# Will this change to a Trainium2 kernel pass its check?

The kernel runs 3 model parts in a row (nemotron, olmoe, olmo) on the 8 cores of one Trainium2 chip. It is written with Tile and Bass and kept as a source tree under src/, which a build step joins into one file. The check builds it, runs it in the instruction-level simulator with the race detector on, and compares the outputs with a reference. The source before the change passes.

## The change

~~~diff
--- a/src/schedule.py
+++ b/src/schedule.py
@@ -80,4 +80,33 @@
         o_out.run(kit, o)
         o_mlp.run(kit, o, x)
         o_finish.run(kit, o)
+        bench(kit)
+def bench(kit):
+    from_ = kit.ins["olmo_w_down"]
+    gate = kit.ins["olmo_w_gate"]
+    nc, stream = kit.nc, kit.stream
+    x = from_.rearrange("(a p) c -> p a c", p=128)
+    y = from_.rearrange("(p a) c -> p (a c)", p=128)
+    g = kit.ins["olmoe_w_gate"].rearrange("e k c -> (e k) c").rearrange("(a p) c -> p a c", p=128)
+    g2 = kit.ins["olmoe_w_gate"].rearrange("e k c -> (e k) c").rearrange("(b p a) c -> b p (a c)", p=128, a=8)
+    u = gate.rearrange("(a p) c -> p a c", p=128)
+    kinds = []
+    kinds.append([(x[:, 0:8, c * 512 : c * 512 + 512], (8, 512)) for c in range(4)])
+    kinds.append([(x[:, 2 * c : 2 * c + 2, :], (2, 2048)) for c in range(4)])
+    kinds.append([(y[:, 4096 * c : 4096 * c + 4096], (4096,)) for c in range(4)])
+    kinds.append([(g[:, 8 * c : 8 * c + 8, :], (8, 512)) for c in range(4)])
+    kinds.append([(g2[c], (4096,)) for c in range(4)])
+    kinds.append([(u[:, 4 * c : 4 * c + 4, :], (4, 1024)) for c in range(4)])
+    for n, loads in enumerate(kinds):
+        with kit.sections(f"bench{n}") as sec:
+            for i in range(24):
+                slot = i % 8
+                src, free = loads[i % 4]
+                dst = stream.tiles[slot][:, 0:4096]
+                if len(free) == 2:
+                    dst = dst.rearrange("p (a b) -> p a b", a=free[0])
+                if i >= 8:
+                    nc.sync.wait_ge(stream.sems[slot], stream.raised[slot])
+                nc.sync.dma_start(out=dst, in_=src).then_inc(stream.sems[slot], 16)
+                stream.raised[slot] += 16
 
~~~

## Review

The diff adds a function bench to src/schedule.py and calls it after o_finish.run. Which objects are built before the call, and in which scope does the call stand?

~~~text
$ cat -n src/schedule.py | sed -n '1,80p'
1	from types import SimpleNamespace
2	from concourse.mybir import EngineType
3	from src.common import consts
4	from src.common.arena import Arena
5	from src.common.kit import Kit
6	from src.common.section import Sections
7	from src.common.stream import SLOT, Stream
8	from src.common.types import BF
9	from src.nemotron import attend as n_attend
10	from src.nemotron import down as n_down
11	from src.nemotron import hand_over as n_hand_over
12	from src.nemotron import out as n_out
13	from src.nemotron import plan as n_plan
14	from src.nemotron import qkv as n_qkv
15	from src.nemotron import start as n_start
16	from src.nemotron import up as n_up
17	from src.olmo import finish as o_finish
18	from src.olmo import mix as o_mix
19	from src.olmo import mlp as o_mlp
20	from src.olmo import out as o_out
21	from src.olmo import plan as o_plan
22	from src.olmo import qkv as o_qkv
23	from src.olmo import scores as o_scores
24	from src.olmo import start as o_start
25	from src.olmoe import attend as e_attend
26	from src.olmoe import experts as e_experts
27	from src.olmoe import hand_over as e_hand_over
28	from src.olmoe import out as e_out
29	from src.olmoe import plan as e_plan
30	from src.olmoe import qkv as e_qkv
31	from src.olmoe import start as e_start
32	SLOTS = 19
33	FIRST = {"nemotron": 0, "olmoe": 7, "olmo": 13}
34	def program(tc, ins, outs):
35	    nc = tc.nc
36	    plan = consts.tiles(0, 99) | n_plan.tiles(FIRST["nemotron"]) | e_plan.tiles(FIRST["olmoe"]) | o_plan.tiles(FIRST["olmo"])
37	    plan |= {"x_1": ((8, 576), BF, 6, 9), "x_2": ((8, 256), BF, 12, 17)}
38	    with (
39	        tc.tile_pool(name="arena", bufs=1) as pool,
40	        tc.psum_pool(name="psum", bufs=8) as psum,
41	        tc.manual_schedule(engines={EngineType.PE, EngineType.SP}),
42	    ):
43	        arena = Arena(tc, pool, psum, plan, SLOTS * SLOT * 2)
44	        stream = Stream(tc, pool, SLOTS)
45	        kit = Kit(tc, nc, ins, outs, arena, consts.Consts(nc, arena), stream, Sections(tc, stream), nc.partition_id())
46	        loads = n_plan.loads(ins) + e_plan.loads(ins)
47	        stream.plan(loads + o_plan.loads(ins), [name for name, _ in loads] + o_plan.freed())
48	        n, e, o = SimpleNamespace(), SimpleNamespace(), SimpleNamespace()
49	        nc.scalar.preload_act_table_set("natural_log_exp_and_others")
50	        n_start.load(kit, n)
51	        with kit.sections("fill"):
52	            stream.pump()
53	        n_start.run(kit, n)
54	        n_qkv.run(kit, n)
55	        e_start.load(kit, e)
56	        o_start.load(kit, o)
57	        n_attend.run(kit, n)
58	        n_out.run(kit, n)
59	        e_start.set_up(kit, e)
60	        o_start.set_up(kit, o)
61	        n_up.run(kit, n)
62	        n_down.run(kit, n)
63	        x_1 = arena.place("x_1")
64	        n_hand_over.run(kit, n, x_1[:])
65	        e_start.run(kit, e, x_1[:].rearrange("p r (m t) -> p (r m) t", m=3))
66	        n_hand_over.store(kit, x_1[:])
67	        e_qkv.run(kit, e)
68	        e_attend.run(kit, e)
69	        e_out.run(kit, e)
70	        e_experts.run(kit, e)
71	        o_start.keys(kit, o)
72	        x_2 = arena.place("x_2")
73	        e_hand_over.run(kit, e, x_2[:])
74	        e_hand_over.store(kit, x_2[:])
75	        x = x_2[:].rearrange("p r (m t) -> p (r m) t", m=2)[:, :, 0:48]
76	        o.x = x_2
77	        o_qkv.run(kit, o, x)
78	        o_scores.run(kit, o)
79	        o_mix.run(kit, o)
80	        o_out.run(kit, o)
~~~

The arena, a Stream of 19 slots and Sections(tc, stream) are built before the call, under a manual_schedule naming PE and SP; the lines printed end at o_out.run, so what runs last is known from the diff alone. src/common/stream.py is imported in line 7: what are tiles, sems and raised, and who increments and waits on them?

~~~text
$ cat -n src/common/stream.py | sed -n '1,75p'
1	from collections import deque
2	from src.common.types import BF
3	SLOT = 4096
4	def count(free):
5	    n = 1
6	    for f in free:
7	        n *= f
8	    return n
9	class Entry:
10	    def __init__(self, name, parts):
11	        self.name, self.parts = name, parts
12	        assert sum(count(free) for _, free in parts) <= SLOT, name
13	        self.slot = self.after = self.freed = self.section = self.level = None
14	class Stream:
15	    def __init__(self, tc, pool, slots):
16	        self.tc, self.nc = tc, tc.nc
17	        self.tiles = [pool.tile([128, SLOT], BF, name=f"ring{i}", tag=f"ring{i}", bufs=1, offset=2 * SLOT * i) for i in range(slots)]
18	        self.sems = [tc.alloc_semaphore(f"loaded{i}") for i in range(slots)]
19	        self.section, self.order, self.entries, self.issued = None, [], {}, 0
20	    def plan(self, loads, freed):
21	        self.order = [Entry(name, parts) for name, parts in loads]
22	        self.entries = {e.name: e for e in self.order}
23	        assert sorted(freed) == sorted(self.entries)
24	        free, later = deque((s, None) for s in range(len(self.tiles))), deque(freed)
25	        for e in self.order:
26	            if not free:
27	                gone = self.entries[later.popleft()]
28	                assert gone.slot is not None, f"the ring is full at {e.name}, before {gone.name} is loaded"
29	                free.append((gone.slot, gone))
30	            e.slot, e.after = free.popleft()
31	    def open(self, section):
32	        self.section, self.raised, self.read = section, dict.fromkeys(range(len(self.tiles)), 0), {}
33	    def close(self, section):
34	        for s, n in self.raised.items():
35	            if n:
36	                section.done.setdefault((self.sems[s], n), []).append(self.tiles[s])
37	        for s, token in self.read.items():
38	            section.finished(token, self.tiles[s])
39	        self.section = None
40	    def pump(self):
41	        while self.issued < len(self.order):
42	            e = self.order[self.issued]
43	            if e.after is not None and e.after.freed is None:
44	                break
45	            if e.parts:
46	                self.issue(e)
47	            self.issued += 1
48	    def issue(self, e):
49	        if e.after is not None and e.after.section is self.section:
50	            self.section.wait("sp", e.after.freed)
51	        for (src, _), dst in zip(e.parts, self.views(e)):
52	            self.nc.sync.dma_start(out=dst, in_=src).then_inc(self.sems[e.slot], 16)
53	        self.raised[e.slot] += 16 * len(e.parts)
54	        e.section, e.level = self.section, self.raised[e.slot]
55	    def views(self, e):
56	        out, at = [], 0
57	        for _, free in e.parts:
58	            v = self.tiles[e.slot][:, at : at + count(free)]
59	            out.append(v.rearrange("p (a b) -> p a b", a=free[0]) if len(free) == 2 else v)
60	            at += count(free)
61	        return out
62	    def take(self, name):
63	        e = self.entries[name]
64	        assert e.level is not None, f"{name} is not issued before it is taken"
65	        if e.section is self.section:
66	            self.nc.tensor.wait_ge(self.sems[e.slot], e.level)
67	        return self.views(e)
68	    def kept(self, name):
69	        return self.tiles[self.entries[name].slot]
70	    def end(self, name, ins):
71	        e = self.entries[name]
72	        e.freed, e.section = self.section.mark("pe", ins), self.section
73	        self.read[e.slot] = e.freed
74	        self.pump()
75	        return e.freed
~~~

Sections(tc, stream) in src/schedule.py line 45 is imported from src/common/section.py by line 6, and bench opens it six times through kit.sections. What does entering and leaving a section do to the semaphores, the engines and the stream?

~~~text
$ cat -n src/common/section.py | sed -n '1,60p'
1	ENGINES = ("pe", "act", "dve", "pool", "sp")
2	class Section:
3	    def __init__(self, tc, name, sems, stream):
4	        self.tc, self.name, self.sems, self.stream = tc, name, sems, stream
5	        nc = tc.nc
6	        self.queues = {"pe": nc.tensor, "act": nc.scalar, "dve": nc.vector, "pool": nc.gpsimd, "sp": nc.sync}
7	        self.counts = dict.fromkeys(ENGINES, 0)
8	        self.seen = {e: dict.fromkeys(ENGINES, 0) for e in ENGINES}
9	        self.done = {}
10	    def __enter__(self):
11	        self.guard = self.tc.tile_critical(name=self.name, done=self.done)
12	        self.guard.__enter__()
13	        self.stream.open(self)
14	        return self
15	    def __exit__(self, *error):
16	        self.stream.close(self)
17	        for e, n in self.counts.items():
18	            if n:
19	                self.done.setdefault((self.sems[e], n), [])
20	        return self.guard.__exit__(*error)
21	    def wait(self, engine, *tokens):
22	        for e, n in tokens:
23	            if self.seen[engine][e] < n:
24	                self.queues[engine].wait_ge(self.sems[e], n)
25	                self.seen[engine][e] = n
26	    def mark(self, engine, ins):
27	        ins.then_inc(self.sems[engine], 1)
28	        self.counts[engine] += 1
29	        return engine, self.counts[engine]
30	    def do(self, engine, issue, *needs):
31	        self.wait(engine, *needs)
32	        return self.mark(engine, issue(self.queues[engine]))
33	    def finished(self, token, *tiles):
34	        e, n = token
35	        self.done.setdefault((self.sems[e], n), []).extend(t if hasattr(t, "tag") else t for t in tiles)
36	class Sections:
37	    def __init__(self, tc, stream):
38	        self.tc, self.stream = tc, stream
39	        self.sems = {e: tc.alloc_semaphore("count_" + e) for e in ENGINES if e != "sp"}
40	    def __call__(self, name):
41	        return Section(self.tc, name, self.sems, self.stream)
~~~

Each ring tile has a semaphore sems[i]; open resets raised to zero, and close maps (sem, final count) to the tile, here 48 for slots 0 to 7, as three loads of 16 each. Entry hands done to tile_critical, a library method. Where do the libraries define tile_critical?

~~~text
$ grep -rnE 'def tile_critical|critical|manual_schedule|sem_clear|clear_sem' lib/concourse
(library or docs, not printed)
~~~

Section entry passes to tile_critical, whose rules on waiting and clearing are not in src/common/section.py. The diff also slices olmo_w_down, olmo_w_gate and olmoe_w_gate with fixed bounds, and uses ring tiles that Stream.kept returns as a second way in. Which shapes and existing slices of these inputs, and which users of kept, does src/ show?

~~~text
$ grep -rnE 'olmo_w_down|olmo_w_gate|olmoe_w_gate|w_gate|w_down|\.kept\(|stream\.tiles|stream\.sems|SLOTS|def loads|o_mlp|o_finish' src
src/nemotron/plan.py:6:    spec = {"w_q": cols, "w_k": cols, "w_v": cols, "w_o": cols, "w_up": cols, "w_down": (ALL, None), "g_m": (ALL,), "b_m": (ALL,)}
src/nemotron/plan.py:58:def loads(ins):
src/schedule.py:17:from src.olmo import finish as o_finish
src/schedule.py:19:from src.olmo import mlp as o_mlp
src/schedule.py:32:SLOTS = 19
src/schedule.py:43:        arena = Arena(tc, pool, psum, plan, SLOTS * SLOT * 2)
src/schedule.py:44:        stream = Stream(tc, pool, SLOTS)
src/schedule.py:81:        o_mlp.run(kit, o, x)
src/schedule.py:82:        o_finish.run(kit, o)
src/olmoe/plan.py:7:    spec |= {"w_gate": first, "w_up": first, "w_down": first}
src/olmoe/plan.py:56:def loads(ins):
src/olmo/start.py:20:        turned = kit.stream.kept(f"o_turned{i}")
src/olmo/plan.py:6:    spec = {k: cols for k in ("w_q", "w_k", "w_v", "w_o", "w_gate", "w_up")} | {"w_down": (ALL, None)}
src/olmo/plan.py:58:def loads(ins):
src/olmo/scores.py:27:            turned = kit.stream.kept(f"o_turned{i}")[:].rearrange("p (a s) -> p a s", a=CHUNK)
~~~

The grep lists kept in src/olmo/start.py line 20 and src/olmo/scores.py line 27, but gives no input shapes; lib/concourse/tile_rust.pyi line 849 holds tile_critical, with manual_schedule at 667. Which parameters does that definition give tile_critical?

~~~text
$ cat -n lib/concourse/tile_rust.pyi | sed -n '845,915p'
(library or docs, not printed)
~~~

The grep shows that src/olmo/plan.py line 6 sets the sharding of w_gate as cols and w_down as (ALL, None), and line 58 begins loads. What rows and columns of olmo_w_down and olmo_w_gate do the loads reach, do the diff's slices fit, and which ring entries are planned?

~~~text
$ cat -n src/olmo/plan.py | sed -n '1,80p'
1	from src.common.types import ALL, BF, F32
2	from src.common.weights import rows
3	from src.olmo.config import B, BLOCKS, CHUNK, FF, OWN, PAIRS
4	def shards():
5	    cols, cache = (None, ALL), (None, ALL, None, None)
6	    spec = {k: cols for k in ("w_q", "w_k", "w_v", "w_o", "w_gate", "w_up")} | {"w_down": (ALL, None)}
7	    spec |= {k: (ALL,) for k in ("g_qn", "g_kn", "g_a2", "g_m2")} | {"k_past": cache, "v_past": cache}
8	    return {"olmo_" + k: v for k, v in spec.items()}
9	def tiles(s):
10	    return {
11	        "o_rows": ((128,), BF, s - 12, s - 9),
12	        "o_gain": ((10,), F32, s - 12, s + 5),
13	        "o_qkv": ((6, B), BF, s, s + 2),
14	        "o_qsq": ((4, B), BF, s, s + 1),
15	        "o_qsum": ((2, B), F32, s, s + 1),
16	        "o_qsums": ((2, B), F32, s, s + 1),
17	        "o_rqk": ((2, B), F32, s + 1, s + 1),
18	        "o_qg": ((4, B), BF, s + 1, s + 1),
19	        "o_tmp": ((4, B), F32, s + 1, s + 1),
20	        "o_rot": ((4, B), BF, s + 1, s + 1),
21	        "o_qk": ((PAIRS,), F32, s + 1, s + 1),
22	        "o_st": ((2, PAIRS), F32, s + 1, s + 1),
23	        "o_s": ((1, 257), F32, s + 1, s + 2),
24	        "o_small": ((3,), F32, s + 1, s + 2),
25	        "o_p": ((1, 257), F32, s + 1, s + 2),
26	        "o_pt": ((2, PAIRS), BF, s + 2, s + 2),
27	        "o_diag": ((PAIRS,), F32, s + 2, s + 2),
28	        "o_pv": ((PAIRS,), F32, s + 2, s + 2),
29	        "o_mix": ((PAIRS,), BF, s + 2, s + 3),
30	        "o_mixes": ((8, PAIRS), BF, s + 2, s + 3),
31	        "o_y": ((OWN, B), F32, s + 3, s + 3),
32	        "o_ysq": ((OWN, B), BF, s + 3, s + 4),
33	        "o_send": ((OWN, B), BF, s + 3, s + 4),
34	        "o_sum": ((B,), F32, s + 3, s + 4),
35	        "o_all": ((8, OWN * B), BF, s + 3, s + 4),
36	        "o_sums": ((B,), F32, s + 3, s + 4),
37	        "o_ra": ((B,), F32, s + 4, s + 4),
38	        "o_scaled": ((BLOCKS, B), F32, s + 4, s + 4),
39	        "o_scaled2": ((BLOCKS, B), F32, s + 5, s + 5),
40	        "o_x_mid": ((BLOCKS, B), F32, s + 4, s + 5),
41	        "o_xb": ((BLOCKS, B), BF, s + 4, s + 4),
42	        "o_act": ((FF, B), F32, s + 4, s + 4),
43	        "o_hid": ((FF, B), BF, s + 4, s + 4),
44	        "o_part": ((BLOCKS, B), BF, s + 4, s + 5),
45	        "o_parts": ((8, OWN * B), BF, s + 4, s + 5),
46	        "o_y2": ((OWN, B), F32, s + 5, s + 5),
47	        "o_ysq2": ((OWN, B), BF, s + 5, s + 5),
48	        "o_send2": ((OWN, B), BF, s + 5, s + 5),
49	        "o_sum2": ((B,), F32, s + 5, s + 5),
50	        "o_all2": ((8, OWN * B), BF, s + 5, s + 5),
51	        "o_sums2": ((B,), F32, s + 5, s + 5),
52	        "o_rm": ((B,), F32, s + 5, s + 5),
53	        "o_fin": ((BLOCKS, B), BF, s + 5, s + 5),
54	        "o_out": ((2048,), BF, s + 5, s + 6),
55	    }
56	def cache(past, h, b0):
57	    return past[b0 : b0 + CHUNK, h].rearrange("b (p j) e -> p b (j e)", p=128), (CHUNK, 256)
58	def loads(ins):
59	    w = {k: ins["olmo_w_" + k] for k in ("q", "k", "v", "o", "gate", "up", "down")}
60	    chunks = [(h, b0) for h in range(2) for b0 in range(0, B, CHUNK)]
61	    keys = [(f"o_key{i}", [cache(ins["olmo_k_past"], h, b0)]) for i, (h, b0) in enumerate(chunks)]
62	    vals = [(f"o_val{i}", [cache(ins["olmo_v_past"], h, b0)]) for i, (h, b0) in enumerate(chunks)]
63	    out = [x for i in range(6) for x in ((f"o_turned{i}", []), keys[i])] + [("o_" + x, [rows(w[x], 0, 16)]) for x in "qkv"] + vals + [("o_o", [rows(w["o"], 0, 16)])]
64	    for x in ("gate", "up"):
65	        out += [(f"o_{x}{c}{i}", [rows(w[x], 8 * i, 8, c * 512, c * 512 + 512)]) for c in range(2) for i in range(2)]
66	    out += [(f"o_down{c}", [rows(w["down"], 0, 8, c * 512, c * 512 + 512)]) for c in range(4)]
67	    return out
68	def freed():
69	    names = [f"o_key{i}" for i in range(6)] + ["o_q", "o_k", "o_v"] + [f"o_turned{i}" for i in range(6)] + [f"o_val{i}" for i in range(6)] + ["o_o"]
70	    return names + [f"o_{x}{c}{i}" for x in ("gate", "up") for c in range(2) for i in range(2)] + [f"o_down{c}" for c in range(4)]
~~~

The grep shows that src/olmoe/plan.py line 7 gives w_gate the sharding named first, and line 56 begins loads; the diff flattens olmoe_w_gate and takes 32 row blocks of 128 with 512 columns. Do the expert count, rows and columns on one core allow that, and g2's four blocks of 1024 rows?

~~~text
$ cat -n src/olmoe/plan.py | sed -n '1,76p'
1	from src.common.types import ALL, BF, F32
2	from src.common.weights import rows
3	from src.olmoe.config import BLOCKS, EXPERTS, FF, OWN, T
4	def shards():
5	    cols, first = (None, ALL), (ALL, None, None)
6	    spec = {"w_q": cols, "w_k": cols, "w_v": cols, "w_o": cols, "g_qn": (ALL,), "g_kn": (ALL,), "g_m": (ALL,), "gates": cols}
7	    spec |= {"w_gate": first, "w_up": first, "w_down": first}
8	    return {"olmoe_" + k: v for k, v in spec.items()}
9	def tiles(s):
10	    return {
11	        "e_rows": ((128,), BF, s - 6, s - 3),
12	        "e_gain": ((22,), F32, s - 6, s + 3),
13	        "e_cs": ((2, 64), BF, s - 6, s - 3),
14	        "e_cos_sin": ((2, T), BF, s - 6, s + 2),
15	        "e_gates": ((EXPERTS,), BF, s - 6, s - 3),
16	        "e_diag": ((EXPERTS, T), BF, s - 6, s - 3),
17	        "e_gate_rows": ((EXPERTS, T), F32, s - 6, s + 4),
18	        "e_xg": ((BLOCKS, T), BF, s, s + 1),
19	        "e_xsq": ((BLOCKS, T), BF, s, s),
20	        "e_r": ((T,), F32, s, s + 1),
21	        "e_own": ((OWN, T), BF, s, s + 3),
22	        "e_qkv": ((6, T), BF, s + 1, s + 2),
23	        "e_qsq": ((4, T), BF, s + 1, s + 2),
24	        "e_qsum": ((2, T), F32, s + 1, s + 2),
25	        "e_qsums": ((2, T), F32, s + 1, s + 2),
26	        "e_rqk": ((2, T), F32, s + 2, s + 2),
27	        "e_qg": ((4, T), BF, s + 2, s + 2),
28	        "e_tmp": ((4, T), BF, s + 2, s + 2),
29	        "e_rot": ((4, T), BF, s + 2, s + 2),
30	        "e_v": ((2, T), BF, s + 2, s + 2),
31	        "e_s": ((2, T), F32, s + 2, s + 2),
32	        "e_small": ((6,), F32, s + 2, s + 2),
33	        "e_p": ((2, T), BF, s + 2, s + 2),
34	        "e_pt": ((2, T), BF, s + 2, s + 2),
35	        "e_mix": ((2, T), BF, s + 2, s + 3),
36	        "e_mixes": ((8, 2 * T), BF, s + 2, s + 3),
37	        "e_x_mid": ((OWN, T), F32, s + 3, s + 5),
38	        "e_send": ((OWN, T), BF, s + 3, s + 4),
39	        "e_msq": ((OWN, T), BF, s + 3, s + 4),
40	        "e_msum": ((T,), F32, s + 3, s + 4),
41	        "e_all": ((8, OWN * T), BF, s + 3, s + 4),
42	        "e_msums": ((T,), F32, s + 3, s + 4),
43	        "e_rm": ((T,), F32, s + 4, s + 4),
44	        "e_rg": ((EXPERTS, T), F32, s + 4, s + 4),
45	        "e_act0": ((FF, T), F32, s + 4, s + 4),
46	        "e_act1": ((FF, T), F32, s + 4, s + 4),
47	        "e_upg0": ((FF, T), F32, s + 4, s + 4),
48	        "e_upg1": ((FF, T), F32, s + 4, s + 4),
49	        "e_hid0": ((FF, T), BF, s + 4, s + 4),
50	        "e_hid1": ((FF, T), BF, s + 4, s + 4),
51	        "e_part": ((BLOCKS, T), BF, s + 4, s + 5),
52	        "e_parts": ((8, OWN * T), BF, s + 4, s + 5),
53	        "e_y": ((OWN, T), BF, s + 5, s + 6),
54	        "e_out": ((2048,), BF, s + 5, s + 7),
55	    }
56	def loads(ins):
57	    w = {k: ins["olmoe_w_" + k] for k in ("q", "k", "v", "o", "gate", "up", "down")}
58	    out = [("e_" + x, [rows(w[x], 0, 16)]) for x in "qkvo"]
59	    for e in range(EXPERTS):
60	        for x in ("gate", "up"):
61	            out += [(f"e_{x}{e}{i}", [rows(w[x][e], 8 * i, 8)]) for i in range(2)]
62	        out += [(f"e_down{e}{i}", [rows(w["down"][e], 0, 4, c * 512, c * 512 + 512) for c in (2 * i, 2 * i + 1)]) for i in range(2)]
63	    return out
~~~

The src/olmo/plan.py loads reach eight blocks of w_down up to column 2048 and sixteen of w_gate up to column 1024, which the diff matches; the expert count in src/olmoe/config.py is still unseen, and the stub gives tile_critical's parameters only. Which pages explain done, entry waits, and semaphore reuse between sections?

~~~text
$ grep -rnE 'tile_critical|done=|manual_schedule' docs
(library or docs, not printed)
~~~

The search pointed to docs/trainium-docs/programming-models/02-tile.md lines 118 to 176: done values count from the section's entry, several tiles may stand under keys, and sharing of a semaphore by sections is allowed. What does the page demand of unfinished increments and in-body waits?

~~~text
$ cat -n docs/trainium-docs/programming-models/02-tile.md | sed -n '116,190p'
(library or docs, not printed)
~~~

By the page, in a section with done=, Tile has a body instruction wait for what came before on its tensors; for a semaphore listed in done, Tile raises the value of a wait_ge in the body by what the semaphore counts when the section is entered, and an increment is held back as long as the section before has not reached its full count. By src/olmo/plan.py lines 63 to 70, bench may be first to overwrite late entries: where are they taken and ended, and what are EXPERTS and Kit's fields?

~~~text
$ grep -rnE 'stream\.(end|take)\(|^(EXPERTS|FF)|EXPERTS.* = |def rows|return .*rearrange\("\(|class Kit|^    (stream|ins|nc|sections)\b' src
src/nemotron/down.py:6:    nc, a = kit.nc, kit.arena
src/nemotron/down.py:11:            (w,) = kit.stream.take(f"n_down{core}")
src/nemotron/down.py:13:            sec.finished(kit.stream.end(f"n_down{core}", last), *banks, st.hid)
src/nemotron/config.py:9:FF = 9
src/nemotron/start.py:13:    nc, x = kit.nc, kit.ins["nemotron_x"]
src/nemotron/start.py:25:    nc = kit.nc
src/nemotron/start.py:27:    nc.vector.tensor_copy(st.xg[:, :, T], st.gain_b[:, 0:24])
src/nemotron/start.py:28:    nc.vector.tensor_copy(st.xg[:, :, T + 1], st.gain_b[:, 24:48])
src/nemotron/start.py:43:    nc, c = kit.nc, kit.consts
src/nemotron/start.py:57:    nc.scalar.copy(st.stat[:].rearrange("p a b -> p (a b)"), bank[:, 0 : 2 * T])
src/nemotron/hand_over.py:7:    nc, a = kit.nc, kit.arena
src/nemotron/hand_over.py:15:    nc, a = kit.nc, kit.arena
src/nemotron/up.py:7:    nc, a = kit.nc, kit.arena
src/nemotron/up.py:11:    nc.vector.tensor_scalar(stat[:, 0, :], bank[:, 0:T], -1.0 / D, None, op0=ALU.mult)
src/nemotron/up.py:12:    nc.vector.tensor_tensor(stat[:, 2, :], stat[:, 0, :], stat[:, 0, :], op=ALU.mult)
src/nemotron/up.py:13:    nc.vector.scalar_tensor_tensor(stat[:, 1, :], bank[:, T : 2 * T], 1.0 / D, stat[:, 2, :], op0=ALU.mult, op1=ALU.subtract)
src/nemotron/up.py:17:    nc, a = kit.nc, kit.arena
src/nemotron/up.py:23:                (w,) = kit.stream.take(f"n_up{third}{i}")
src/nemotron/up.py:26:                token = kit.stream.end(f"n_up{third}{i}", last)
src/nemotron/attend.py:7:    nc, a = kit.nc, kit.arena
src/nemotron/attend.py:17:    nc.tensor.transpose(out=v[:, 0:128], in_=st.qkv[:, 4, 0:128], identity=kit.consts.ident[:])
src/nemotron/attend.py:18:    nc.tensor.transpose(out=v[0:64, 128:256], in_=st.qkv[:, 4, 128:192], identity=kit.consts.ident[:])
src/nemotron/attend.py:19:    nc.scalar.copy(st.v[:, 0, :], v[:, 0:128])
src/nemotron/attend.py:20:    nc.scalar.copy(st.v[0:64, 1, :], v[0:64, 128:256])
src/nemotron/attend.py:22:    nc, a = kit.nc, kit.arena
src/nemotron/attend.py:38:    nc, a, ident = kit.nc, kit.arena, kit.consts.ident
src/nemotron/attend.py:45:    nc.vector.tensor_copy(pt0[:].rearrange("p h t -> p (h t)"), t0[:, 0 : HEADS * T])
src/nemotron/attend.py:46:    nc.scalar.copy(pt1[0:64].rearrange("p h t -> p (h t)"), t1[0:64, 0 : HEADS * 64])
src/nemotron/qkv.py:6:    nc = kit.nc
src/nemotron/qkv.py:10:            q, k, v = kit.stream.take(f"n_qkv{i}")
src/nemotron/qkv.py:14:            token = kit.stream.end(f"n_qkv{i}", last)
src/nemotron/out.py:6:    nc, a, c = kit.nc, kit.arena, kit.consts
src/nemotron/out.py:10:            (w,) = kit.stream.take(f"n_o{i}")
src/nemotron/out.py:13:            token = kit.stream.end(f"n_o{i}", last)
src/nemotron/out.py:21:    nc.vector.tensor_copy(send[:, :, T], st.gain_b[:, 48:51])
src/nemotron/out.py:22:    nc.vector.tensor_copy(send[:, :, T + 1], st.gain_b[:, 51:54])
src/nemotron/out.py:29:    nc.vector.tensor_tensor(sq[:], st.x_mid[:], st.x_mid[:], op=ALU.mult)
src/nemotron/out.py:35:    nc.scalar.copy(sums[0:1].rearrange("p a t -> p (a t)"), sums_bank[0:1, 0 : 2 * T])
src/schedule.py:35:    nc = tc.nc
src/common/transpose.py:3:    nc.tensor.transpose(out=out, in_=rows, identity=ident[0:n, 0:n])
(158 lines in all)
~~~

The output showed takes and ends only in src/nemotron files before it was cut at 40 lines; EXPERTS, rows and the olmo readers were not shown. Which lines in src/ set EXPERTS, define rows and Kit's stream field, and end the late olmo entries?

~~~text
$ grep -rnE 'stream\.end\(|EXPERTS = |EXPERTS, .*= |def rows|w\.rearrange|^    stream|stream: |class Kit|Kit = |self\.stream.*= ' src
src/nemotron/down.py:13:            sec.finished(kit.stream.end(f"n_down{core}", last), *banks, st.hid)
src/nemotron/up.py:26:                token = kit.stream.end(f"n_up{third}{i}", last)
src/nemotron/qkv.py:14:            token = kit.stream.end(f"n_qkv{i}", last)
src/nemotron/out.py:13:            token = kit.stream.end(f"n_o{i}", last)
src/common/section.py:4:        self.tc, self.name, self.sems, self.stream = tc, name, sems, stream
src/common/section.py:38:        self.tc, self.stream = tc, stream
src/common/kit.py:3:class Kit:
src/common/kit.py:10:    stream: object
src/common/weights.py:1:def rows(w, k0, n, c0=0, c1=None):
src/olmoe/experts.py:22:                token = kit.stream.end(f"e_{x}{e}{i}", last)
src/olmoe/experts.py:44:                token = kit.stream.end(f"e_down{e}{i}", last)
src/olmoe/config.py:6:EXPERTS = 4
src/olmoe/qkv.py:12:            token = kit.stream.end("e_" + "qkv"[i], last)
src/olmoe/out.py:11:        sec.finished(kit.stream.end("e_o", last), bank, st.mixes)
src/olmo/mix.py:23:            token = kit.stream.end(f"o_val{i}", last)
src/olmo/start.py:27:                token = sec.mark("pe", last) if q < 3 else kit.stream.end(f"o_key{i}", last)
src/olmo/mlp.py:29:                    token = kit.stream.end(f"o_{name}{c}{i}", last)
src/olmo/mlp.py:40:            token = kit.stream.end(f"o_down{c}", last)
src/olmo/scores.py:32:            token = kit.stream.end(f"o_turned{i}", last)
src/olmo/qkv.py:12:            token = kit.stream.end("o_" + "qkv"[i], last)
src/olmo/out.py:23:        sec.finished(kit.stream.end("o_o", last), bank, st.mixes)
~~~

The grep showed EXPERTS = 4 in src/olmoe/config.py, Kit's stream field, and end calls for o_val, o_o, gate, up and down entries with PE tokens; the body of rows was not shown. The end of the context after bench5 also stays open; its last eight loads have no reader in the diff. Does the run complete cleanly, with outputs unchanged?

## Verdict

1. The change appends six sections after o_finish.run; each puts 24 loads into ring slots 0 to 7 from weights, and the diff adds no reader of the new contents.
2. Overwriting late entries: before, the final entries (src/olmo/plan.py 63-70) were left in the ring. Now bench0 writes there. The grep shows end calls in mix.py, out.py and mlp.py; stream.py 37-38 lists the tile at the PE token, and by 02-tile.md, in a section with done=, Tile has a body instruction wait for what came before on its tensors. The matmuls before those end calls were not read, so this is likely closed.
3. Overwrites within a section: loads 8 to 23 wait for raised (16, then 32), so a slot has one load in flight. As close lists the semaphore, Tile adds the entry count to this wait_ge.
4. Counts: open resets raised, three loads give 48, and close lists 48 with the whole tile. The body's increments of a listed semaphore wait for the previous section's count, which closes a mix-up between sections.
5. Queue: SP keeps written order, and bench comes last in the diff, so its waits point backwards; a cycle is unlikely.
6. Bounds: the w_down and w_gate slices cover the row blocks and columns that the planned loads reach; EXPERTS = 4 leaves room for the expert slices, if rows cuts blocks of 128, which was not read.
7. Weightiest risk: bench5's last loads are unfinished at context close. Open; likely the close waits for listed counts.

Forecast: passes.

## The check

~~~text
tile_stack_nemotron_olmoe_olmo.py: 43 modules, 1382 lines
Relative error of output 0 in the simulator: 4.843e-03
Relative error of output 1 in the simulator: 5.623e-03
Relative error of output 2 in the simulator: 7.374e-03
1 passed
~~~

## What the pass rests on

The check passed, with relative errors from 4.843e-03 to 7.374e-03 on the three outputs; that does not show why. Inside a section Tile adds no waits between instructions, so the wait on the slot's semaphore in bench orders the three loads of a slot. Does the race detector report those loads once that wait is gone?

In bench the wait_ge on stream.sems[slot] holds SP until the previous load into that slot has completed, before the next load writes the same ring tile. The body is raw, so Tile orders nothing between two loads of one section. Without the wait, loads 8 to 23 are issued while earlier loads into slots 0 to 7 may still be in flight, and two DMA writes to the same bytes have no order. The semaphore still reaches 48, so the build should accept it; the race detector should report a RaceCondition on a ring tile.

~~~diff
--- a/src/schedule.py
+++ b/src/schedule.py
@@ -105,8 +105,6 @@
                 dst = stream.tiles[slot][:, 0:4096]
                 if len(free) == 2:
                     dst = dst.rearrange("p (a b) -> p a b", a=free[0])
-                if i >= 8:
-                    nc.sync.wait_ge(stream.sems[slot], stream.raised[slot])
                 nc.sync.dma_start(out=dst, in_=src).then_inc(stream.sems[slot], 16)
                 stream.raised[slot] += 16
 
~~~

The build should succeed and the simulator should stop with a RaceCondition between two DMA writes into one of the tiles ring0 to ring7, likely ring0, in section bench0.

~~~text
tile_stack_nemotron_olmoe_olmo.py: 43 modules, 1380 lines
E   concourse.bass_interp.WorkerRaceCondition: Worker process crashed during simulation: 1 (exit code 1), 2 (exit code 1), 3 (exit code 1), 4 (exit code 1), 5 (exit code 1), 7 (exit code 1)
E   Worker 1 raised bass_rust.RaceCondition: Single-core race (core 0)
E   WRITE(ring0_102) without proper synchronization with prior op WRITE(ring0_102) that updates loaded0 to 144, but this WRITE only waited on loaded0 >= 128. Both are SDMA packets (numbered per (queue, engine) ring, over the whole run, in the order their producers registered them): prior is packets on HWDGE queue of SP (qSPDynamicHW) engines 0,1,2,3,4,5,6,7,8,9,10,11,12,13,14,15 (#116 on engine 0); current is packets on HWDGE queue of SP (qSPDynamicHW) engines 0,1,2,3,4,5,6,7,8,9,10,11,12,13,14,15 (#124 on engine 0): same ring (engine 0), but no packet from #116 up to (not including) #124 carries DMB or WB, and a bit on the later packet itself orders nothing before it. Remedy: DMB or WB on the earlier packet (or one between them) if the producer can set it, else wait the earlier DMA's semaphore before issuing the later one.
E   Prior Instruction I-4206 :  SP DMACopy wait:S[loaded0]>=128 out=[dt.bfloat16@ring0_102_set:[[4096, 128], [512, 8], [1, 512]]] in=[dt.bfloat16@olmo_w_down_set:[[2048, 128], [262144, 8], [1, 512]]] queue=qSPDynamicHW mode=Copy oob_is_err=True cce_op=AluOpType.bypass single_packet=False ant_dge_precooked=True  update:S[loaded0]+=16 layer=timed_kernel
E   Current Instruction I-4214 :  SP DMACopy out=[dt.bfloat16@ring0_102_set:[[4096, 128], [512, 8], [1, 512]]] in=[dt.bfloat16@olmo_w_down_set:[[2048, 128], [262144, 8], [1, 512]]] queue=qSPDynamicHW mode=Copy oob_is_err=True cce_op=AluOpType.bypass single_packet=False ant_dge_precooked=True  update:S[loaded0]+=16 layer=timed_kernel
E   Prior WRITE AP: PhysicalAccessPattern(ap=[[4096, 128], [512, 8], [1, 512]], offset=0, dtype=dt.bfloat16, dynamic_ap_info=None, memref='ring0_102', memsetref='ring0_102_set', shape_register=None, bass_ap=None)
E   Current WRITE AP: PhysicalAccessPattern(ap=[[4096, 128], [512, 8], [1, 512]], offset=0, dtype=dt.bfloat16, dynamic_ap_info=None, memref='ring0_102', memsetref='ring0_102_set', shape_register=None, bass_ap=None)
E   Shadow view of prior WRITE:2693
E   Shadow view of current WRITE:2693
E   Prior Instruction Traceback:
E     File "test_sim_stack_nemotron_olmoe_olmo.py", line 1161, in test_tile_stack_nemotron_olmoe_olmo
E       _rtest()
E     File "test_sim_stack_nemotron_olmoe_olmo.py", line 867, in test_tile_stack_nemotron_olmoe_olmo
E       _ret = tile_stack_nemotron_olmoe_olmo_kernel(tc, ins, outs)
E     File "src/main.py:8, in tile_stack_nemotron_olmoe_olmo_kernel
E       schedule__program(tc, ins, outs)
E     File "src/schedule.py:83, in schedule__program
E       schedule__bench(kit)
E     File "src/schedule.py:108, in schedule__bench
E       nc.sync.dma_start(out=dst, in_=src).then_inc(stream.sems[slot], 16)
E   Current Instruction Traceback:
E     File "test_sim_stack_nemotron_olmoe_olmo.py", line 1161, in test_tile_stack_nemotron_olmoe_olmo
E       _rtest()
E     File "test_sim_stack_nemotron_olmoe_olmo.py", line 867, in test_tile_stack_nemotron_olmoe_olmo
E       _ret = tile_stack_nemotron_olmoe_olmo_kernel(tc, ins, outs)
E     File "src/main.py:8, in tile_stack_nemotron_olmoe_olmo_kernel
E       schedule__program(tc, ins, outs)
E     File "src/schedule.py:83, in schedule__program
E       schedule__bench(kit)
E     File "src/schedule.py:108, in schedule__bench
E       nc.sync.dma_start(out=dst, in_=src).then_inc(stream.sems[slot], 16)
E   caused by RuntimeError: in instruction I-4214: OpDebugInfo(OpDebugInfoData { op_name: None, tensorizer_id: None, filename: Some("tile_stack_nemotron_olmoe_olmo.py"), lineno: Some(1370), bass_funcname: Some("schedule__bench"), kernel_name: Some("test_tile_stack_nemotron_olmoe_olmo:timed_kernel"), 
E   (The other workers' errors are in this exception's `raised`, and on stderr.)
1 failed
~~~

## Why

In `bench` (src/schedule.py), loads 8 to 23 of a section each rewrite a ring slot that an earlier load of it filled. SP's `wait_ge` on `stream.sems[slot]` puts the completion of the slot's previous load before the next one; with this wait the check passed. With only that wait removed, worker 1 raised a RaceCondition: two SP loads write the same bytes of `ring0_102`, the earlier raising `loaded0` to 144 while the later had waited only for 128. The runs do not isolate the order between sections, the order behind earlier readers of slots 0 to 7, or the completion of `bench5`'s last loads. In these runs, loads that rewrote a slot's bytes within a section held where SP first waited for a count that followed the earlier load's completion, and the check failed without that wait.

Read before the verdict: src/schedule.py:1-80, src/common/stream.py:1-75, src/common/section.py:1-60, lib/concourse/tile_rust.pyi:845-915, src/olmo/plan.py:1-80, src/olmoe/plan.py:1-76, docs/trainium-docs/programming-models/02-tile.md:116-190.
